# Will this change to a Trainium2 kernel pass its check?

The kernel runs 3 model parts in a row (whispe, codegen350, persimmon) on the 8 cores of one Trainium2 chip. It is written with Tile and Bass and kept as a source tree under src/, which a build step joins into one file. The check builds it, runs it in the instruction-level simulator with the race detector on, and compares the outputs with a reference. The source before the change passes.

## The change

~~~diff
--- a/src/common/sems.py
+++ b/src/common/sems.py
@@ -11,7 +11,7 @@
     rq sw t2 r1 rr vt vtt ve
     sq fa fu bc br be bs bu
     f3 y3
-    sent sent_p0 sent_p1 got0 got1 got20 got21 got22 got23 fin
+    sent sent_p0 sent_p1 got0 got0b got1 got20 got21 got22 got23 fin
 """.split()
 REMOTE = """
     hello
--- a/src/main.py
+++ b/src/main.py
@@ -17,7 +17,8 @@
     nc = tc.nc
     with ExitStack() as stack:
         K = Kit(tc, ins, outs, Arena(nc, stack), Sems(tc))
-        K.y0 = nc.dram_tensor("y0_rows", [768, 1024], BF, addr_space="Shared")
+        K.y0 = nc.dram_tensor("y0_rows", [512, 1024], BF, addr_space="Shared")
+        K.y0b = nc.dram_tensor("y0_last", [256, 1024], BF, addr_space="Shared")
         K.y1 = nc.dram_tensor("y1_rows", [512, 1024], BF, addr_space="Shared")
         K.y2 = [nc.dram_tensor(f"y2_cols{n}", [256, 512], BF, addr_space="Shared") for n in range(4)]
         layers(K)
--- a/src/schedule.py
+++ b/src/schedule.py
@@ -74,7 +74,7 @@
         qkv.keep(K, b, x)
 def whispe_rounds(K):
     A = first.HEADS
-    ahead = {(0, 0): (1, 1), (0, 3): (2, 0), (1, 0): (2, 1)}
+    ahead = {(0, 1): (1, 1), (0, 4): (2, 0), (1, 1): (2, 1)}
     for b in range(3):
         for k in range(6):
             attention.piece(K, A, b, b, k)
@@ -83,11 +83,11 @@
             if (b, k) in ahead:
                 r, T = ahead[b, k]
                 attention.score_half(K, A, r, r, T)
-            if (b, k) in ((0, 4), (1, 2)):
+            if (b, k) in ((0, 5), (1, 3)):
                 if b == 0:
                     K.pe.wait_ge(K.sem.colv, 1)
                 attention.maxima_row(K, A, b + 1, b + 1, bank=7)
-            if (b, k) == (1, 4):
+            if (b, k) == (1, 5):
                 tables.turn(K)
             if (b, k) == (2, 2):
                 oproj.turn(K, 0)
@@ -138,9 +138,9 @@
             quadnorm.combine(K, 3)
             norm2.finish(K, 0)
             fuse.chunk(K, 3)
+    quadnorm.turn(K, 3, 0)
     fuse.chunk(K, 4)
     ffn1.down_first(K, 2)
-    quadnorm.turn(K, 3, 0)
     out1.add(K, 1)
     norm2.read(K, 1)
     pieces1(K, 2)
@@ -154,9 +154,9 @@
         ffn1.deal(K, b, n)
 def codegen(K):
     A = second.HEADS
+    quadnorm.turn(K, 4, 1)
     qkv2.project(K, 0)
     qkv2.take(K, 0)
-    quadnorm.turn(K, 4, 1)
     qkv2.rotate(K, 0)
     qkv2.turn_values(K, 0)
     ffn2.up(K, 0, 0)
@@ -171,21 +171,21 @@
     heads2(K, 1)
     out1.send(K, 0)
     out1.send(K, 1)
-    for pair in range(2):
-        ffn2.up(K, 1, pair)
-        ffn2.gelu(K, 1, pair)
-    K.act.preload_act_table_set("exp_and_others")
+    ffn2.up(K, 1, 0)
+    ffn2.gelu(K, 1, 0)
     qkv2.wait_heads(K)
     attention.score_half(K, A, 3, 1, 0)
+    ffn2.up(K, 1, 1)
+    ffn2.gelu(K, 1, 1)
+    K.act.preload_act_table_set("exp_and_others")
+    attention.score_half(K, A, 3, 1, 1)
     ffn2.up(K, 0, 1, tiles=(0,))
-    attention.score_half(K, A, 3, 1, 1)
+    attention.maxima_row(K, A, 3, 1)
     ffn2.up(K, 0, 1, tiles=(1,))
-    attention.maxima_row(K, A, 3, 1)
-    out1.add(K, 2)
     attention.piece(K, A, 3, 1, 0)
     attention.piece(K, A, 3, 1, 1)
     K.pe.wait_ge(K.sem.ge, 18)
-    K.pe.wait_ge(K.sem.yq, 3)
+    K.pe.wait_ge(K.sem.hs, 5)
     attention.score_half(K, A, 4, 0, 0, banks=(0, 6))
     attention.piece(K, A, 3, 1, 2)
     attention.values(K, A, 3, 1, 0)
@@ -195,12 +195,14 @@
     attention.values(K, A, 3, 1, 2)
     attention.values(K, A, 3, 1, 3)
     ffn2.mixed(K, 1)
+    out1.add(K, 2)
     attention.maxima_row(K, A, 4, 0, bank=0)
     ffn2.down_first(K, 1)
     attention.piece(K, A, 4, 0, 0)
     attention.piece(K, A, 4, 0, 1)
     ffn2.turn_mix(K, 1)
     pieces2(K, 1)
+    K.pool.wait_ge(K.sem.r_p[3][1], exchange.HERE)
     out1.send(K, 2)
     attention.values(K, A, 4, 0, 0)
     attention.values(K, A, 4, 0, 1)
@@ -241,8 +243,7 @@
         if m == 2:
             out2.add(K, 0)
             out2.send(K, 0)
-    K.sp.wait_ge(K.sem.r_h[5], exchange.HERE)
-    landed_rows(K, K.sp, (0, 1, 2), K.sem.got0)
+    landed_rows(K, K.pool, (2,), K.sem.got0b)
     landed_rows(K, K.pool, (3, 4), K.sem.got1)
     for n in range(4):
         for T in range(2):
@@ -273,10 +274,11 @@
     stream.stream(K, first.load("wo0"), loads1.loads(K))
     stream.stream(K, second.load("wq"), loads2.loads(K))
     stream.stream(K, third.load("wu0"), loads3.loads(K))
+    landed_rows(K, K.sp, (0, 1), K.sem.got0)
 def layers(K):
     S, m = K.sem, K.mem
     prelude(K)
-    done = {(S.got0, 1): [K.y0[:, :]], (S.got1, 1): [K.y1[:, :]], **{(S.got2[n], 1): [K.y2[n][:, :]] for n in range(4)}, (S.fin, 2): [*(t[:] for t in m.placed), m.psum[:]]}
+    done = {(S.got0, 1): [K.y0[:, :]], (S.got0b, 1): [K.y0b[:, :]], (S.got1, 1): [K.y1[:, :]], **{(S.got2[n], 1): [K.y2[n][:, :]] for n in range(4)}, (S.fin, 2): [*(t[:] for t in m.placed), m.psum[:]]}
     with K.tc.tile_critical(name="layers", done=done):
         weights(K)
         whispe_heads(K)
@@ -285,7 +287,8 @@
         codegen(K)
         persimmon(K)
         finish(K)
-    K.sp.dma_start(out=K.outs[0][:, :], in_=K.y0[:, :])
+    K.sp.dma_start(out=K.outs[0][0:512, :], in_=K.y0[:, :])
+    K.sp.dma_start(out=K.outs[0][512:768, :], in_=K.y0b[:, :])
     K.sp.dma_start(out=K.outs[1][:, :], in_=K.y1[:, :])
     for n in range(4):
         K.sp.dma_start(out=K.outs[2][:, 512 * n : 512 * n + 512], in_=K.y2[n][:, :])
--- a/src/whispe/out.py
+++ b/src/whispe/out.py
@@ -5,5 +5,5 @@
     K.dve.wait_ge(K.sem.zc, b + 1)
     fold.output_rows(K, b, K.mem.z[:, b, :])
 def send(K, b):
-    fold.send_rows(K, b, K.y0[block(b), :])
+    fold.send_rows(K, b, K.y0[block(b), :] if b < 2 else K.y0b[:, :])
 
~~~

## Review

The diff moves waits, splits the y0 output into two tensors, and reorders attention work in src/schedule.py. What does src/schedule.py show in its first 80 lines?

~~~text
$ cat -n src/schedule.py | sed -n '1,80p'
1	from src.codegen350 import config as second
2	from src.codegen350 import ffn as ffn2
3	from src.codegen350 import loads as loads2
4	from src.codegen350 import norm as norm2
5	from src.codegen350 import out as out2
6	from src.codegen350 import qkv as qkv2
7	from src.codegen350 import tables
8	from src.common import attention, consts, exchange, quadnorm, stream, vectors
9	from src.common.exchange import SENT, SHARED
10	from src.persimmon import config as third
11	from src.persimmon import ffn as ffn3
12	from src.persimmon import fuse
13	from src.persimmon import loads as loads3
14	from src.persimmon import norm as norm3
15	from src.persimmon import out as out3
16	from src.whispe import config as first
17	from src.whispe import ffn as ffn1
18	from src.whispe import loads as loads1
19	from src.whispe import norm_in, oproj, qkv
20	from src.whispe import out as out1
21	def prelude(K):
22	    consts.vectors(K)
23	    consts.units(K)
24	    consts.masks(K)
25	    consts.first_columns(K)
26	def whispe_heads(K):
27	    A = first.HEADS
28	    K.act.preload_act_table_set("exp_and_others")
29	    consts.warm(K, 40, 6)
30	    vectors.quad_tables(K)
31	    K.pe.wait_ge(K.sem.tq4, 2)
32	    stats(K, 0)
33	    for i in (0, 1):
34	        norm_in.normalize(K, i)
35	        norm_in.turn(K, i)
36	    consts.warm(K, 12, 6)
37	    stats(K, 1)
38	    norm_in.gain(K, 0)
39	    for i in (2, 3):
40	        norm_in.normalize(K, i)
41	        norm_in.turn(K, i)
42	    stats(K, 2)
43	    qkv.project(K, 0)
44	    norm_in.gain(K, 1)
45	    keep(K, 0)
46	    for i in (4, 5):
47	        norm_in.normalize(K, i)
48	        norm_in.turn(K, i)
49	    qkv.project(K, 1)
50	    norm_in.gain(K, 2)
51	    keep(K, 1)
52	    qkv.project(K, 2)
53	    keep(K, 2)
54	    exchange.hello(K)
55	    tables.widen(K)
56	    K.pe.wait_ge(K.sem.hev, 20)
57	    K.pe.wait_ge(K.sem.hevv, 4)
58	    K.pe.wait_ge(K.sem.qe, 8)
59	    attention.score_half(K, A, 0, 0, 0)
60	    K.pe.wait_ge(K.sem.qe, 9)
61	    consts.warm(K, 8, 4)
62	    attention.score_half(K, A, 0, 0, 1, banks=(4, 6), after=0)
63	    K.pe.wait_ge(K.sem.mx, 2)
64	    consts.warm(K, 14, 0)
65	    attention.maxima_row(K, A, 0, 0)
66	    attention.score_half(K, A, 1, 1, 0)
67	    vectors.later_vectors(K)
68	    K.pe.wait_ge(K.sem.aug, 12)
69	def stats(K, b):
70	    for i in (2 * b, 2 * b + 1):
71	        norm_in.stats(K, i)
72	def keep(K, b):
73	    for x in range(3):
74	        qkv.keep(K, b, x)
75	def whispe_rounds(K):
76	    A = first.HEADS
77	    ahead = {(0, 0): (1, 1), (0, 3): (2, 0), (1, 0): (2, 1)}
78	    for b in range(3):
79	        for k in range(6):
80	            attention.piece(K, A, b, b, k)
~~~

The second half of src/schedule.py holds codegen. In which order do the old lines put the waits and score halves there?

~~~text
$ cat -n src/schedule.py | sed -n '155,234p'
155	def codegen(K):
156	    A = second.HEADS
157	    qkv2.project(K, 0)
158	    qkv2.take(K, 0)
159	    quadnorm.turn(K, 4, 1)
160	    qkv2.rotate(K, 0)
161	    qkv2.turn_values(K, 0)
162	    ffn2.up(K, 0, 0)
163	    ffn2.gelu(K, 0, 0)
164	    for c in (5, 6, 7):
165	        fuse.chunk(K, c)
166	    K.pool.wait_ge(*quadnorm.arrived(K, 4))
167	    deal1(K, 2)
168	    K.pe.wait_ge(K.sem.rq, 2)
169	    K.pe.wait_ge(K.sem.ve, 1)
170	    consts.warm(K, 16, 2)
171	    heads2(K, 1)
172	    out1.send(K, 0)
173	    out1.send(K, 1)
174	    for pair in range(2):
175	        ffn2.up(K, 1, pair)
176	        ffn2.gelu(K, 1, pair)
177	    K.act.preload_act_table_set("exp_and_others")
178	    qkv2.wait_heads(K)
179	    attention.score_half(K, A, 3, 1, 0)
180	    ffn2.up(K, 0, 1, tiles=(0,))
181	    attention.score_half(K, A, 3, 1, 1)
182	    ffn2.up(K, 0, 1, tiles=(1,))
183	    attention.maxima_row(K, A, 3, 1)
184	    out1.add(K, 2)
185	    attention.piece(K, A, 3, 1, 0)
186	    attention.piece(K, A, 3, 1, 1)
187	    K.pe.wait_ge(K.sem.ge, 18)
188	    K.pe.wait_ge(K.sem.yq, 3)
189	    attention.score_half(K, A, 4, 0, 0, banks=(0, 6))
190	    attention.piece(K, A, 3, 1, 2)
191	    attention.values(K, A, 3, 1, 0)
192	    attention.piece(K, A, 3, 1, 3)
193	    attention.values(K, A, 3, 1, 1)
194	    attention.score_half(K, A, 4, 0, 1, banks=(0, 6))
195	    attention.values(K, A, 3, 1, 2)
196	    attention.values(K, A, 3, 1, 3)
197	    ffn2.mixed(K, 1)
198	    attention.maxima_row(K, A, 4, 0, bank=0)
199	    ffn2.down_first(K, 1)
200	    attention.piece(K, A, 4, 0, 0)
201	    attention.piece(K, A, 4, 0, 1)
202	    ffn2.turn_mix(K, 1)
203	    pieces2(K, 1)
204	    out1.send(K, 2)
205	    attention.values(K, A, 4, 0, 0)
206	    attention.values(K, A, 4, 0, 1)
207	    ffn2.mixed(K, 0)
208	    ffn2.gelu(K, 0, 1)
209	    ffn2.down_first(K, 0)
210	    ffn2.turn_mix(K, 0)
211	    out2.add(K, 1)
212	    norm3.read(K)
213	    for T in range(2):
214	        ffn2.down(K, 0, 0, T)
215	    quadnorm.combine(K, 5)
216	    norm3.finish(K)
217	    ffn2.down(K, 0, 1, 0)
218	    quadnorm.turn(K, 5, 2)
219	    ffn2.down(K, 0, 1, 1)
220	    for n in range(2):
221	        ffn2.deal(K, 0, n)
222	    out2.send(K, 1)
223	def heads2(K, b):
224	    qkv2.project(K, b)
225	    qkv2.take(K, b)
226	    qkv2.rotate(K, b)
227	    qkv2.turn_values(K, b)
228	def pieces2(K, b):
229	    for n in range(2):
230	        for T in range(2):
231	            ffn2.down(K, b, n, T)
232	        ffn2.deal(K, b, n)
233	def persimmon(K):
234	    fuse.bias_rows(K)
~~~

Those lines showed the order of calls but the banks of only some of them. Hazards now named: PSUM banks of moved score halves, the yq to hs wait swap, the later out1.add 2, and both quadnorm.turn moves. The score_half, maxima_row and piece calls bear on the PSUM hazard. Which banks, waits and increments does src/common/attention.py give to each?

~~~text
$ cat -n src/common/attention.py | sed -n '1,80p'
1	from dataclasses import dataclass
2	from src.common.kit import ACT, ALU, AX, BF, block, heads
3	SCALE = 0.125
4	@dataclass(frozen=True)
5	class Attention:
6	    keys: int
7	    causal: bool
8	    piece0: dict
9	    score_banks: tuple
10	    mix_bank: int
11	    def chunks(self, b):
12	        return min(2 * b + 2, self.keys // 128) if self.causal else self.keys // 128
13	    def first(self, b, k):
14	        return max(0, 128 * k - 256 * b) if self.causal else 0
15	def score_half(K, A, r, b, T, banks=None, after=None):
16	    S, m, banks = K.sem, K.mem, banks or A.score_banks
17	    q0 = 256 * b + 128 * T
18	    top = q0 + 128 if A.causal else A.keys
19	    out = [m.bank(banks[h], 2 if A.keys > 512 else 1) for h in range(2)]
20	    K.pe.wait_ge(S.mx, 4 * r + 2 * T if after is None else after)
21	    spans = [(k, min(top, k + 512)) for k in range(0, top, 512)]
22	    for k0, k1 in spans:
23	        for h in range(2):
24	            last = not A.causal and k1 == top
25	            ins = K.pe.matmul(out[h][:, k0:k1], lhsT=m.qn[heads(h), q0 : q0 + 128], rhs=m.kn[heads(h), k0:k1], start=True, stop=not A.causal or k1 < top)
26	            if last:
27	                ins.then_inc(S.sc, 1)
28	    if A.causal:
29	        for h in range(2):
30	            K.pe.matmul(out[h][:, q0:top], lhsT=m.ident[:], rhs=m.mask_qk[:], start=False, stop=True).then_inc(S.sc, 1)
31	    K.dve.wait_ge(S.sc, 4 * r + 2 * T + 2)
32	    width = 1024 if A.keys > 512 else 512
33	    step = (banks[1] - banks[0]) * 512 // width
34	    first = banks[0] * 512 // width
35	    both = m.psum[:].rearrange("q (x k) -> q x k", k=width)[:, first : first + step + 1 : step, 0:top]
36	    K.dve.tensor_reduce(out=m.mcol[:, r % 2, T::2], in_=both, axis=AX.X, op=ALU.max, negate=True).then_inc(S.mx, 2)
37	def maxima_row(K, A, r, b, bank=None):
38	    S, m, n = K.sem, K.mem, A.piece0[r]
39	    out = m.bank(4 + n % 2 if bank is None else bank).bitcast(BF)[64:65, 0:512]
40	    K.pe.wait_ge(S.mx, 4 * r + 4)
41	    if n >= 2 and bank is None:
42	        K.pe.wait_ge(S.ex, n - 1)
43	    for i in range(4):
44	        ins = K.pe.transpose(out[:, 128 * i : 128 * i + 128], m.mcol[:, r % 2, i : i + 1], m.ident[:])
45	    ins.then_inc(S.mr, 1)
46	    K.act.wait_ge(S.mr, r + 1)
47	    K.act.copy(out=m.qa[64:65, :, block(b)], in_=out.rearrange("o (h q) -> o h q", h=2)).then_inc(S.mq, 1)
48	def piece(K, A, r, b, k):
49	    S, m, n, f = K.sem, K.mem, A.piece0[r] + k, A.first(b, k)
50	    bank = m.bank(4 + n % 2)
51	    if k == 0:
52	        K.pe.wait_ge(S.mq, r + 1)
53	    if n >= 2:
54	        K.pe.wait_ge(S.ex, n - 1)
55	    diagonal = A.causal and 128 * k >= 256 * b
56	    K.pe.matmul(bank[:, 0:256], lhsT=m.ident[:], rhs=m.qn[:, 0:256], start=True, stop=True)
57	    for h in range(2):
58	        at = 256 * h + f
59	        ins = K.pe.matmul(bank[:, at : 256 * h + 256], lhsT=m.ka[:, h, 128 * k : 128 * k + 128], rhs=m.qa[:, h, 256 * b + f : 256 * b + 256], start=True, stop=not diagonal)
60	        if diagonal:
61	            ins = K.pe.matmul(bank[:, at : at + 128], lhsT=m.ident[:], rhs=m.mask_kq[:], start=False, stop=True)
62	    ins.then_inc(S.s2, 1)
63	    K.act.wait_ge(S.s2, n + 1)
64	    if n >= 4:
65	        K.act.wait_ge(S.av, n - 3)
66	    both = bank.rearrange("k (h q) -> k h q", h=2)
67	    K.act.activation(out=m.pT[:, n % 4, :, f:256], in_=both[:, :, f:256], func=ACT.Exp, scale=SCALE).then_inc(S.ex, 1)
68	def values(K, A, r, b, k):
69	    S, m, n = K.sem, K.mem, A.piece0[r] + k
70	    bank = m.bank(A.mix_bank)
71	    K.pe.wait_ge(S.ex, n + 1)
72	    if k == 0 and r:
73	        K.pe.wait_ge(S.mix, r)
74	        if r == 4:
75	            K.pe.wait_ge(S.mg, 4)
76	    for T in range(2):
77	        if A.causal and 128 * k >= 256 * b + 128 * (T + 1):
78	            continue
79	        for h in range(2):
80	            ins = K.pe.matmul(
~~~

The diff moves two quadnorm.turn calls in src/schedule.py, one of them at line 159. What banks, waits and counts does src/common/quadnorm.py hold for combine and turn?

~~~text
$ cat -n src/common/quadnorm.py | sed -n '1,80p'
1	from src.common.exchange import HERE, gather
2	from src.common.kit import ALU, BF, EPS
3	DV0 = 12
4	def chain_bank(K, q):
5	    return K.mem.bank(7 if q in (0, 2) else 6)
6	def read(K, q, src):
7	    S, st, mv = K.sem, K.mem.stat[:, q, :], K.mem.mv[:, q, :]
8	    K.dve.bn_stats(out=st, in_=src).then_inc(S.dv, 1)
9	    K.dve.wait_ge(S.dv, DV0 + 4 * q + 1)
10	    K.dve.bn_aggr(out=mv, in_=st).then_inc(S.dv, 1)
11	    K.dve.wait_ge(S.dv, DV0 + 4 * q + 2)
12	    K.dve.scalar_tensor_tensor(out=mv[:, 1:2], in0=mv[:, 0:1], scalar=mv[:, 0:1], in1=mv[:, 1:2], op0=ALU.mult, op1=ALU.add).then_inc(S.cmb, 1)
13	def combine(K, q):
14	    S, m = K.sem, K.mem
15	    K.pe.wait_ge(S.cmb, q + 1)
16	    K.pe.matmul(chain_bank(K, q)[:, 256:258], lhsT=m.quad[:].rearrange("k j t -> k (j t)"), rhs=m.mv[:, q, :], start=True, stop=True).then_inc(S.cmo, 1)
17	def finish(K, q, src, gain=None, bias=None):
18	    S, m = K.sem, K.mem
19	    mom = chain_bank(K, q)[:, 256:258]
20	    cent, out, var, rstd = m.cent[:, q % 2, :], m.hq[:, q % 2, :], m.var[:, q : q + 1], m.rstd[:, q : q + 1]
21	    K.dve.wait_ge(S.cmo, q + 1)
22	    K.dve.tensor_scalar(out=var, in0=mom[:, 0:1], scalar1=mom[:, 0:1], scalar2=mom[:, 1:2], op0=ALU.mult, op1=ALU.subtract).then_inc(S.dv, 1)
23	    K.dve.wait_ge(S.dv, DV0 + 4 * q + 3)
24	    K.dve.tensor_scalar(out=var, in0=var, scalar1=-1.0, scalar2=EPS, op0=ALU.mult, op1=ALU.add).then_inc(S.vr, 1)
25	    K.pool.wait_ge(S.vr, q + 1)
26	    K.pool.tensor_tensor(out=rstd, in0=var, in1=m.half[:], op=ALU.pow).then_inc(S.pw, 1)
27	    if gain is not None:
28	        K.dve.scalar_tensor_tensor(out=cent, in0=src, scalar=mom[:, 0:1], in1=gain, op0=ALU.subtract, op1=ALU.mult).then_inc(S.dv, 1)
29	        K.dve.wait_ge(S.dv, DV0 + 4 * q + 4)
30	    K.dve.wait_ge(S.pw, q + 1)
31	    if q >= 2:
32	        K.dve.wait_ge(S.tq, q - 1)
33	    if gain is not None:
34	        K.dve.scalar_tensor_tensor(out=out, in0=cent, scalar=rstd, in1=bias, op0=ALU.mult, op1=ALU.add).then_inc(S.hq, 1)
35	    else:
36	        K.dve.tensor_scalar(out=out, in0=src, scalar1=mom[:, 0:1], scalar2=rstd, op0=ALU.subtract, op1=ALU.mult).then_inc(S.hq, 1)
37	def turn(K, q, slot):
38	    S, m = K.sem, K.mem
39	    out = chain_bank(K, q).bitcast(BF)[:, 640:896]
40	    K.pe.wait_ge(S.hq, q + 1)
41	    for u in range(2):
42	        t = K.pe.transpose(out[:, 128 * u : 128 * u + 128], m.hq[:, q % 2, u:256:2], m.ident[:])
43	    t.then_inc(S.tq, 1)
44	    K.act.wait_ge(S.tq, q + 1)
45	    K.act.copy(out=m.hT[:, q, :], in_=out).then_inc(S.hs, 1)
46	    K.pool.wait_ge(S.hs, q + 1)
47	    gather(K, m.every[:, slot], m.hT[:, q, :], S.r_h[q])
48	def gathered(K, slot, c):
49	    j, u = divmod(c, 2)
50	    at = 32 * (4 * u + j)
51	    return K.mem.every[:, slot, :, at : at + 32]
52	def arrived(K, q):
53	    return K.sem.r_h[q], HERE
~~~

Lines 4 to 47 of src/common/quadnorm.py put chains 3, 4 and 5 in bank 6. src/whispe/out.py calls fold.output_rows and fold.send_rows per the diff. The later out1.add 2 hangs on fold.output_rows. What waits, banks and counts does src/common/fold.py hold?

~~~text
$ cat -n src/common/fold.py | sed -n '1,80p'
1	from src.common.exchange import HERE, place_rows
2	from src.common.kit import ALU, quarter, rows_of
3	def fold(K, f, slot, at):
4	    S, m, out = K.sem, K.mem, K.mem.bank(6)[:, 0:256]
5	    if f:
6	        K.pe.wait_ge(S.yq, f)
7	        K.pe.wait_ge(S.hs, f + 3 if f < 3 else f + 2)
8	    for j in range(4):
9	        K.pe.matmul(out[rows_of(j)], lhsT=m.ones[at : at + 1, 0:32], rhs=m.bd12[at : at + 1, quarter(j)], start=True, stop=False)
10	    for n in range(2):
11	        K.pe.wait_ge(S.r_p[f][n], HERE)
12	        for T in range(2):
13	            for j in (2 * n, 2 * n + 1):
14	                t = K.pe.matmul(out[rows_of(j)], lhsT=m.sel[:, T, :], rhs=m.pe[:, slot, T, quarter(j)], start=False, stop=T == 1)
15	    t.then_inc(S.fo, 1)
16	def output_rows(K, f, residual):
17	    S, m = K.sem, K.mem
18	    K.dve.wait_ge(S.fo, f + 1)
19	    K.dve.tensor_tensor(out=m.y[:, f, :], in0=m.bank(6)[:, 0:256], in1=residual, op=ALU.add).then_inc(S.yq, 1)
20	def send_rows(K, f, dst):
21	    K.pool.wait_ge(K.sem.yq, f + 1)
22	    place_rows(K, dst, K.mem.y[:, f, :], K.sem.r_y[f])
~~~

Lines 4 to 15 of src/common/fold.py write bank 6 with waits on yq, hs and r_p, and with none on mx, while line 194 of src/schedule.py scores into banks 0 and 6. Does ffn2.mixed supply a wait that covers that DVE read of bank 6?

~~~text
$ cat -n src/codegen350/ffn.py | sed -n '1,80p'
1	from src.codegen350.config import CHUNKS, HEADS, ROUND, load
2	from src.common import ffn, quadnorm
3	from src.common.attention import mix
4	from src.common.kit import BF, halves_first
5	from src.common.stream import landed
6	NUMBER = {(0, 0): 12, (1, 0): 14, (1, 1): 16, (0, 1): 18}
7	GELUS = {0: (14, 20), 1: (16, 18)}
8	def up(K, b, pair, tiles=(0, 1)):
9	    if (b, pair) == (0, 0):
10	        for j in range(4):
11	            K.pe.wait_ge(*landed(K, load(f"wu{j}")))
12	    for e in tiles:
13	        ffn.up(K, NUMBER[b, pair] + e, 2 * pair + e, K.mem.wu2, CHUNKS, lambda c: quadnorm.gathered(K, b, c))
14	def gelu(K, b, pair):
15	    K.act.wait_ge(K.sem.dn, 12)
16	    for e in range(2):
17	        m = 2 * pair + e
18	        ffn.gelu(K, NUMBER[b, pair] + e, K.mem.colb[:, 2 + e, 2 + pair : 3 + pair], K.mem.hid[:, b, m, :])
19	def turn_mix(K, b):
20	    S, m, r = K.sem, K.mem, ROUND[b]
21	    out = m.bank(HEADS.mix_bank).bitcast(BF)[:, 640:896]
22	    K.pe.wait_ge(S.mix, r + 1)
23	    for T in range(2):
24	        ins = K.pe.transpose(out[:, 128 * T : 128 * T + 128], m.mix[:, r, T, :], m.ident[:])
25	    ins.then_inc(S.mt, 1)
26	    K.act.wait_ge(S.mt, r + 1)
27	    K.act.copy(out=halves_first(m.mixT[:, b, :]), in_=out.rearrange("q (s T p) -> q s T p", s=8, T=2)).then_inc(S.mg, 1)
28	def mixed(K, b):
29	    mix(K, HEADS, ROUND[b], b)
30	def terms(K, b):
31	    return [(K.mem.hid[:, b, k, :], K.mem.wd2[:, k, :]) for k in range(4)], [(K.mem.mixT[:, b, :], K.mem.wo2)]
32	def down_first(K, b):
33	    i, hidden = ROUND[b], terms(K, b)[0]
34	    if i == 3:
35	        for name in ("wo", "wd0", "wd1", "wd2", "wd3"):
36	            K.pe.wait_ge(*landed(K, load(name)))
37	    for pair in range(2):
38	        K.pe.wait_ge(K.sem.ge, GELUS[b][pair])
39	        for T in range(2):
40	            ffn.down(K, i, 0, T, hidden[2 * pair : 2 * pair + 2], start=pair == 0, stop=False)
41	def down(K, b, n, T):
42	    S, mem, i = K.sem, K.mem, ROUND[b]
43	    if (n, T) == (0, 0):
44	        K.pe.wait_ge(S.mg, i + 1)
45	    if (i, n, T) == (3, 1, 0):
46	        K.pe.wait_ge(S.ex, 24)
47	    hidden, mixed_rows = terms(K, b)
48	    ffn.down(K, i, n, T, mixed_rows if n == 0 else hidden + mixed_rows, start=n > 0)
49	    sent = [((S.sent_p0, 64), (S.sent_p1, 32))[b]] if n == 0 else []
50	    ffn.keep(K, i, n, T, mem.part[:, b, T, 512 * n : 512 * n + 512], sent)
51	def deal(K, b, n):
52	    S, mem, i, half = K.sem, K.mem, ROUND[b], slice(512 * n, 512 * n + 512)
53	    ffn.deal(K, i, n, mem.pe[:, b, :, half], mem.part[:, b, :, half], S.r_p[i][n], (S.sent_p0, S.sent_p1)[b])
~~~

Bank 6 also depends on values, which line 68 starts. What waits do values and any mix helper in src/common/attention.py put on PE and DVE after the last score half?

~~~text
$ cat -n src/common/attention.py | sed -n '66,130p'
66	    both = bank.rearrange("k (h q) -> k h q", h=2)
67	    K.act.activation(out=m.pT[:, n % 4, :, f:256], in_=both[:, :, f:256], func=ACT.Exp, scale=SCALE).then_inc(S.ex, 1)
68	def values(K, A, r, b, k):
69	    S, m, n = K.sem, K.mem, A.piece0[r] + k
70	    bank = m.bank(A.mix_bank)
71	    K.pe.wait_ge(S.ex, n + 1)
72	    if k == 0 and r:
73	        K.pe.wait_ge(S.mix, r)
74	        if r == 4:
75	            K.pe.wait_ge(S.mg, 4)
76	    for T in range(2):
77	        if A.causal and 128 * k >= 256 * b + 128 * (T + 1):
78	            continue
79	        for h in range(2):
80	            ins = K.pe.matmul(
81	                bank[:, 65 * (2 * T + h) : 65 * (2 * T + h) + 65], lhsT=m.pT[:, n % 4, h, 128 * T : 128 * T + 128], rhs=m.v[:, k, h, :],
82	                start=(k, T, h) == (0, 0, 0), stop=k == A.chunks(b) - 1, skip_group_check=True,
83	            )
84	    ins.then_inc(S.av, 1)
85	def mix(K, A, r, b):
86	    S, m = K.sem, K.mem
87	    rows = m.bank(A.mix_bank)[:, 0:260].rearrange("q (g c) -> q g c", g=4)
88	    K.dve.wait_ge(S.av, A.piece0[r] + A.chunks(b))
89	    K.dve.reciprocal(out=m.rsum[:].unsqueeze(2), in_=rows[:, :, 64:65]).then_inc(S.rs, 1)
90	    K.dve.wait_ge(S.rs, r + 1)
91	    out = m.mix[:, r].rearrange("q T (h c) -> q (T h) c", h=2)
92	    K.dve.tensor_tensor(out=out, in0=rows[:, :, 0:64], in1=m.rsum[:].unsqueeze(2).broadcast_to([128, 4, 64]), op=ALU.mult).then_inc(S.mix, 1)
~~~

The score widths and banks depend on the codegen configuration, and lines 19 to 35 of src/common/attention.py use them. Which keys, causal flag, piece0, score_banks and mix_bank does src/codegen350/config.py set?

~~~text
$ cat -n src/codegen350/config.py | sed -n '1,60p'
1	from src.common.attention import Attention
2	from src.whispe.config import LOADS as BEFORE
3	NAME = "codegen350_"
4	CHUNKS = 8
5	ROUND = {1: 3, 0: 4}
6	HEADS = Attention(keys=512, causal=True, piece0={3: 18, 4: 22}, score_banks=(2, 3), mix_bank=7)
7	LOADS = "wq wk wv wo wu0 wu1 wu2 wu3 wd0 wd1 wd2 wd3".split()
8	Q0 = 9
9	AUG0 = 12
10	def load(name):
11	    return len(BEFORE) + LOADS.index(name)
~~~

Which lines of src/codegen350 take a bank or wait on the PE engine?

~~~text
$ grep -rnE 'bank\(|slot_of|pe\.wait_ge|dve\.wait_ge|act\.wait_ge|pool\.wait_ge' src/codegen350
src/codegen350/norm.py:3:    K.dve.wait_ge(K.sem.yq, b + 1)
src/codegen350/tables.py:5:    K.pool.wait_ge(S.aug, AUG0)
src/codegen350/tables.py:8:        K.pool.wait_ge(S.t2, x + 1)
src/codegen350/tables.py:15:    out = m.bank(7).bitcast(BF)
src/codegen350/tables.py:16:    K.pe.wait_ge(S.t2, 3)
src/codegen350/tables.py:17:    K.pe.wait_ge(S.mq, 3)
src/codegen350/tables.py:23:    K.dve.wait_ge(S.tab, 1)
src/codegen350/ffn.py:11:            K.pe.wait_ge(*landed(K, load(f"wu{j}")))
src/codegen350/ffn.py:15:    K.act.wait_ge(K.sem.dn, 12)
src/codegen350/ffn.py:21:    out = m.bank(HEADS.mix_bank).bitcast(BF)[:, 640:896]
src/codegen350/ffn.py:22:    K.pe.wait_ge(S.mix, r + 1)
src/codegen350/ffn.py:26:    K.act.wait_ge(S.mt, r + 1)
src/codegen350/ffn.py:36:            K.pe.wait_ge(*landed(K, load(name)))
src/codegen350/ffn.py:38:        K.pe.wait_ge(K.sem.ge, GELUS[b][pair])
src/codegen350/ffn.py:44:        K.pe.wait_ge(S.mg, i + 1)
src/codegen350/ffn.py:46:        K.pe.wait_ge(S.ex, 24)
src/codegen350/qkv.py:8:    K.pe.wait_ge(*quadnorm.arrived(K, 3 + b))
src/codegen350/qkv.py:10:        K.pe.wait_ge(S.ea, 6)
src/codegen350/qkv.py:11:        K.pe.wait_ge(S.ev, 6)
src/codegen350/qkv.py:13:        K.pe.wait_ge(S.rq, 2)
src/codegen350/qkv.py:14:        K.pe.wait_ge(S.ve, 1)
src/codegen350/qkv.py:15:    outs = (m.bank(2)[:, 0:256], m.bank(2)[:, 256:512], m.bank(3)[:, 0:256])
src/codegen350/qkv.py:17:        K.pe.wait_ge(*landed(K, load(name)))
src/codegen350/qkv.py:24:        K.act.wait_ge(S.sw, 2)
src/codegen350/qkv.py:25:        K.act.wait_ge(S.t2, T0 + 2)
src/codegen350/qkv.py:26:        K.act.wait_ge(S.vtt, 1)
src/codegen350/qkv.py:28:        K.act.wait_ge(S.q, Q0 + 3 * b + 2)
src/codegen350/qkv.py:29:        K.act.copy(out=m.turn_q[:, x, :], in_=m.bank(2)[:, 256 * x : 256 * x + 256]).then_inc(S.rq, 1)
src/codegen350/qkv.py:30:    K.act.wait_ge(S.q, Q0 + 3 * b + 3)
src/codegen350/qkv.py:31:    K.act.copy(out=m.turn_v[:], in_=m.bank(3)[:, 0:256]).then_inc(S.vt, 1)
src/codegen350/qkv.py:35:        K.pool.wait_ge(S.colv, 2)
src/codegen350/qkv.py:36:        K.dve.wait_ge(S.colv, 2)
src/codegen350/qkv.py:38:        K.pe.wait_ge(S.r1, 2)
src/codegen350/qkv.py:39:        K.pool.wait_ge(S.aug, AUG0 + 4)
src/codegen350/qkv.py:42:        K.pe.wait_ge(S.rq, n + 1)
src/codegen350/qkv.py:43:        K.pe.matmul(m.bank(4 + x)[:, 0:256], lhsT=m.swap[:], rhs=m.turn_q[:, x, :], start=True, stop=True).then_inc(S.sw, 1)
src/codegen350/qkv.py:44:        K.pool.wait_ge(S.rq, n + 1)
src/codegen350/qkv.py:46:        K.dve.wait_ge(S.sw, n + 1)
src/codegen350/qkv.py:47:        K.dve.tensor_tensor(out=m.turn_1[:, x, :], in0=m.bank(4 + x)[:, 0:256], in1=m.sin[:, block(b)], op=ALU.mult).then_inc(S.r1, 1)
src/codegen350/qkv.py:48:        K.dve.wait_ge(S.r1, n + 1)
(50 lines in all)
~~~

Lines 2 to 7 of src/codegen350/config.py make the heads causal, and src/common/attention.py lines 85 to 92 give mix no PE wait, so the mx 20 gap before fold 2 stays open. Does the residual side or any other wait in src/whispe/out.py close it?

~~~text
$ cat -n src/whispe/out.py | sed -n '1,20p'
1	from src.common import fold
2	from src.common.kit import block
3	def add(K, b):
4	    fold.fold(K, b, b, 0)
5	    K.dve.wait_ge(K.sem.zc, b + 1)
6	    fold.output_rows(K, b, K.mem.z[:, b, :])
7	def send(K, b):
8	    fold.send_rows(K, b, K.y0[block(b), :])
~~~

The moved quadnorm.turn 3, 0 now crosses fuse.chunk 4, whose use of banks was not shown. Which banks, engines and waits does src/persimmon/fuse.py use?

~~~text
$ cat -n src/persimmon/fuse.py | sed -n '1,70p'
1	from src.common.kit import ACT, ALU
2	from src.common.stream import landed
3	from src.persimmon.config import load
4	GAIN, BIAS, UP = 8, 16, 4
5	def chunk(K, c):
6	    S, m = K.sem, K.mem
7	    j, u = divmod(c, 2)
8	    K.act.wait_ge(*landed(K, load(f"wu{8 + c}")))
9	    if c >= 2:
10	        K.act.wait_ge(S.fu, c - 1)
11	    tmp = m.tmp3[:, c % 2, :]
12	    K.act.activation(out=tmp, in_=m.wu3[:, 8 + c, :], func=ACT.Copy, scale=m.colb[:, u, GAIN + 4 + j : GAIN + 5 + j]).then_inc(S.fa, 1)
13	    K.dve.wait_ge(*landed(K, load(f"wu{c}")))
14	    if c == 0:
15	        K.dve.wait_ge(S.zp, 3)
16	    K.dve.wait_ge(S.fa, c + 1)
17	    g0 = m.colb[:, u, GAIN + j : GAIN + j + 1]
18	    K.dve.scalar_tensor_tensor(out=m.w3[:, c, :], in0=m.wu3[:, c, :], scalar=g0, in1=tmp, op0=ALU.mult, op1=ALU.add).then_inc(S.fu, 1)
19	def columns(K):
20	    m = K.mem
21	    src = m.colb[:, 0:2, BIAS : BIAS + 8].rearrange("p u r -> p r u").unsqueeze(3).broadcast_to([128, 8, 2, 32])
22	    K.dve.tensor_copy(out=m.bcol[:].rearrange("p (r u) x -> p r u x", u=2), in_=src).then_inc(K.sem.bc, 1)
23	def bias_rows(K):
24	    S, m = K.sem, K.mem
25	    K.pe.wait_ge(S.bc, 1)
26	    K.pe.wait_ge(S.mq, 5)
27	    K.pe.wait_ge(S.ge, 20)
28	    for n in range(2):
29	        for s in range(4):
30	            for g in range(4):
31	                c = 4 * s + g
32	                ins = K.pe.matmul(
33	                    m.bank(n)[32 * g : 32 * g + 32], lhsT=m.bcol[:, c, :], rhs=m.wu3[:, c, 512 * n : 512 * n + 512], start=s == 0, stop=s == 3
34	                )
35	        ins.then_inc(S.br, 1)
36	    for n in range(2):
37	        K.act.wait_ge(S.br, n + 1)
38	        K.act.copy(out=m.brow[:, 512 * n : 512 * n + 512], in_=m.bank(n)).then_inc(S.be, 1)
39	def bias_sum(K):
40	    S, m, out = K.sem, K.mem, K.mem.bank(7)[:, 0:8]
41	    K.pe.wait_ge(S.be, 2)
42	    for t in range(8):
43	        ins = K.pe.matmul(out[:, t : t + 1], lhsT=m.brow[:, 128 * t : 128 * t + 128], rhs=m.ones[:, 0:1], start=True, stop=True)
44	    ins.then_inc(S.bs, 1)
45	    K.dve.wait_ge(S.bs, 1)
46	    up = m.colb[:, 2:4, UP : UP + 4].rearrange("p v r -> p r v")
47	    K.dve.scalar_tensor_tensor(
48	        out=m.bup3[:].rearrange("p (r v) -> p r v", v=2), in0=out.rearrange("p (r v) -> p r v", v=2), scalar=1.0 / 32, in1=up, op0=ALU.mult, op1=ALU.add
49	    ).then_inc(S.bu, 1)
~~~

mx 20 is the mark of the DVE read in question. Which lines over all of src wait on or increment mx, sc or mq?

~~~text
$ grep -rnE '\.(mx|sc|mq)\b' src
src/schedule.py:63:    K.pe.wait_ge(K.sem.mx, 2)
src/common/attention.py:20:    K.pe.wait_ge(S.mx, 4 * r + 2 * T if after is None else after)
src/common/attention.py:27:                ins.then_inc(S.sc, 1)
src/common/attention.py:30:            K.pe.matmul(out[h][:, q0:top], lhsT=m.ident[:], rhs=m.mask_qk[:], start=False, stop=True).then_inc(S.sc, 1)
src/common/attention.py:31:    K.dve.wait_ge(S.sc, 4 * r + 2 * T + 2)
src/common/attention.py:36:    K.dve.tensor_reduce(out=m.mcol[:, r % 2, T::2], in_=both, axis=AX.X, op=ALU.max, negate=True).then_inc(S.mx, 2)
src/common/attention.py:40:    K.pe.wait_ge(S.mx, 4 * r + 4)
src/common/attention.py:47:    K.act.copy(out=m.qa[64:65, :, block(b)], in_=out.rearrange("o (h q) -> o h q", h=2)).then_inc(S.mq, 1)
src/common/attention.py:52:        K.pe.wait_ge(S.mq, r + 1)
src/persimmon/fuse.py:26:    K.pe.wait_ge(S.mq, 5)
src/codegen350/tables.py:17:    K.pe.wait_ge(S.mq, 3)
~~~

fold.fold has no mx wait; the mx grep lists attention.py line 40 as the wait for mx 20. The mx gap in bank 6 remains unclosed by any line read. Does the check report a data race between the fold and the DVE reduce?

## Verdict

1. The change moves out1.add 2 from before both halves of round 4 to after ffn2.mixed 1, before maxima_row 4. It also replaces the PE wait yq 3 by hs 5.
2. Bank 6, first side: hs 5 marks the ACT copy of quadnorm.turn 4 (quadnorm.py 45), which follows fold 1 through yq 2. The score half may therefore enter bank 6.
3. Bank 6, second side: round 4, T = 1 has keys 512 and top = 256, so PE writes columns 0:256 of banks 0 and 6. DVE reads them in attention.py 36 and then raises mx to 20.
4. Before, fold 2 was finished by yq 3 ahead of the score halves of round 4, and PE met mx 20 in maxima_row, line 40, before its next write to bank 6. Now fold 2 writes bank 6, columns 0:256 (fold.py 4 and 9), ahead of that wait. PE meets ex 21 and 22, yq 2, hs 5 and r_p of fold 2; none follows that DVE reduce. mix adds DVE work only. This should fire and weighs most.
5. The turns wait on hq; fuse.chunk (fuse.py 5 to 18) uses no PSUM. Closed.
6. Result: a data race on bank 6.

Forecast: data race.

## The check

~~~text
tile_stack_whispe_codegen350_persimmon.py: 33 modules, 1374 lines
E   concourse.bass_interp.WorkerRaceCondition: Worker process crashed during simulation: 1 (exit code 1), 2 (exit code 1), 3 (exit code 1), 4 (exit code 1), 5 (exit code 1), 6 (exit code 1), 7 (exit code 1), 8 (exit code 1)
E   Worker 1 raised bass_rust.PsumBankConflict: PSUM bank conflict (core 0): DVE READ(banks) and the earlier PE WRITE(banks) both use PSUM bank 6, partitions 0-31, and nothing orders them: the earlier instruction is PE instruction #936 and engine DVE is only synchronized with PE instructions through #929. Two engines may not access one 2048-byte PSUM bank within the same 32-partition quadrant at the same time, reads included and whether or not their bytes overlap (here partitions 0-31 on PE and 0-127 on DVE): the bank is one single-ported RAM per partition and the hardware does not arbitrate. On trn2 the NEFF runs to completion and NRT reports TRAINIUM_NC_ERROR_TYPE_PSUM_COLLISION (NRT_EXEC_COMPLETED_WITH_ERR, code 1004), a colliding read can return corrupted data and a colliding Activation or DVE write is mostly dropped; measured for every pairing of a PE write, an Activation read or write and a DVE read or write in one block, clean across quadrants and across banks. Order the two with a semaphore wait, or put them on different banks. (neuron-cc's scheduler fences such pairs, in a p
E   Prior Instruction I-2113 :  PE Matmult wait:S[hs]>=5 out=[dt.float32@banks_set+3072:[[4096, 32], [1, 256]]] in=[dt.bfloat16@timed_kernel/bd12_135_set:[[1024, 1], [1, 256]], dt.bfloat16@timed_kernel/ones_122_set:[[128, 1], [1, 32]]] start_tensor_calc=True stop_tensor_calc=False tile_size=(32, 32) tile_position=(0, 0)  layer=timed_kernel
E   Current Instruction I-2098 : DVE TensorReduce out=[dt.bfloat16@timed_kernel/mcol_151_set+1:[[8, 128], [2, 2]]] in=[dt.float32@banks_set:[[4096, 128], [3072, 2], [1, 256]]] op=AluOpType.max axis=AxisListType.X negate=True  update:S[mx]+=2 layer=timed_kernel
E   Prior WRITE AP: PhysicalAccessPattern(ap=[[4096, 32], [1, 256]], offset=3072, dtype=dt.float32, dynamic_ap_info=None, memref='banks', memsetref='banks_set', shape_register=None, bass_ap=None)
E   Current READ AP: PhysicalAccessPattern(ap=[[4096, 128], [3072, 2], [1, 256]], offset=0, dtype=dt.float32, dynamic_ap_info=None, memref='banks', memsetref='banks_set', shape_register=None, bass_ap=None)
E   Prior Instruction Traceback:
E     File "test_sim_stack_whispe_codegen350_persimmon.py", line 1161, in test_tile_stack_whispe_codegen350_persimmon
E       _rtest()
E     File "test_sim_stack_whispe_codegen350_persimmon.py", line 867, in test_tile_stack_whispe_codegen350_persimmon
E       _ret = tile_stack_whispe_codegen350_persimmon_kernel(tc, ins, outs)
E     File "src/main.py:24, in tile_stack_whispe_codegen350_persimmon_kernel
E       schedule__layers(K)
E     File "src/schedule.py:287, in schedule__layers
E       schedule__codegen(K)
E     File "src/schedule.py:198, in schedule__codegen
E       whispe_out__add(K, 2)
E     File "src/whispe/out.py:4, in whispe_out__add
E       common_fold__fold(K, b, b, 0)
E     File "src/common/fold.py:9, in common_fold__fold
E       K.pe.matmul(out[common_kit__rows_of(j)], lhsT=m.ones[at : at + 1, 0:32], rhs=m.bd12[at : at + 1, common_kit__quarter(j)], start=True, stop=False)
E   Current Instruction Traceback:
E     File "test_sim_stack_whispe_codegen350_persimmon.py", line 1161, in test_tile_stack_whispe_codegen350_persimmon
E       _rtest()
E     File "test_sim_stack_whispe_codegen350_persimmon.py", line 867, in test_tile_stack_whispe_codegen350_persimmon
E       _ret = tile_stack_whispe_codegen350_persimmon_kernel(tc, ins, outs)
E     File "src/main.py:24, in tile_stack_whispe_codegen350_persimmon_kernel
E       schedule__layers(K)
E     File "src/schedule.py:287, in schedule__layers
E       schedule__codegen(K)
E     File "src/schedule.py:194, in schedule__codegen
E       common_attention__score_half(K, A, 4, 0, 1, banks=(0, 6))
E     File "src/common/attention.py:36, in common_attention__score_half
E       K.dve.tensor_reduce(out=m.mcol[:, r % 2, T::2], in_=both, axis=common_kit__AX.X, op=common_kit__ALU.max, negate=True).then_inc(S.mx, 2)
E   (The other workers' errors are in this exception's `raised`, and on stderr.)
1 failed
~~~

## Finding the cause

The message names the PE matmul of fold 2 at src/common/fold.py line 9 against the DVE reduce of line 36 in attention.py, in bank 6. Which wait does src/whispe/oproj.py put ahead of turn 0?

~~~text
$ cat -n src/whispe/oproj.py | sed -n '1,55p'
1	from src.common import quadnorm
2	from src.common.attention import mix
3	from src.common.exchange import HERE, deal_tokens
4	from src.common.kit import ALU, BF, quarter, rows_of
5	from src.common.stream import landed
6	from src.whispe.config import HEADS, load
7	def deal_mix(K, b):
8	    S, m = K.sem, K.mem
9	    mix(K, HEADS, b, b)
10	    K.pool.wait_ge(S.mix, b + 1)
11	    deal_tokens(K, m.mixg[:, b], m.mix[:, b], S.r_mix[b])
12	def turn(K, b):
13	    S, m = K.sem, K.mem
14	    out = quadnorm.chain_bank(K, b).bitcast(BF)[:, 640:896]
15	    if b == 0:
16	        K.pe.wait_ge(S.colv, 2)
17	    elif b == 1:
18	        K.pe.wait_ge(S.mix, 3)
19	    else:
20	        K.pe.wait_ge(S.hs, 1)
21	    K.pe.wait_ge(S.r_mix[b], HERE)
22	    for s in range(8):
23	        ins = K.pe.transpose(out[:, 32 * s : 32 * s + 32], m.mixg[:, b, s, :], m.ident[0:32, 0:32])
24	    ins.then_inc(S.mt, 1)
25	    K.dve.wait_ge(S.mt, b + 1)
26	    K.dve.tensor_copy(out=m.mixgT[:, b % 2], in_=out.rearrange("p (s t) -> p s t", s=8)).then_inc(S.mg, 1)
27	def project(K, b):
28	    S, m, out = K.sem, K.mem, quadnorm.chain_bank(K, b)[:, 0:256]
29	    if b == 0:
30	        for j in range(4):
31	            K.dve.wait_ge(*landed(K, load(f"xq{j}")))
32	    K.pe.wait_ge(S.mg, b + 1)
33	    for j in range(4):
34	        K.pe.matmul(out[rows_of(j)], lhsT=m.ones[0:1, 0:32], rhs=m.bo1[0:1, quarter(j)], start=True, stop=False)
35	    for s in range(8):
36	        if b == 0 and s % 2 == 0:
37	            K.pe.wait_ge(*landed(K, load(f"wo{s // 2}")))
38	        for j in range(4):
39	            ins = K.pe.matmul(out[rows_of(j)], lhsT=m.mixgT[:, b % 2, s, :], rhs=m.wo1[:, s, quarter(j)], start=False, stop=s == 7)
40	    ins.then_inc(S.zp, 1)
41	    K.dve.wait_ge(S.zp, b + 1)
42	    K.dve.tensor_tensor(out=m.z[:, b, :], in0=out, in1=m.xq[:, b, :], op=ALU.add).then_inc(S.zc, 1)
43	    K.dve.wait_ge(S.zc, b + 1)
44	    quadnorm.read(K, b, m.z[:, b, :])
45	def finish(K, b):
46	    m = K.mem
47	    if b == 0:
48	        K.dve.wait_ge(K.sem.tq4, 2)
49	    quadnorm.finish(K, b, m.z[:, b, :], m.tableq[:, 0, :], m.tableq[:, 1, :])
~~~

The same message puts fold 2 at line 198 of the changed src/schedule.py. Which exact lines now surround the moved out1.add and maxima_row?

~~~text
$ cat -n src/schedule.py | sed -n '170,226p'
170	    consts.warm(K, 16, 2)
171	    heads2(K, 1)
172	    out1.send(K, 0)
173	    out1.send(K, 1)
174	    ffn2.up(K, 1, 0)
175	    ffn2.gelu(K, 1, 0)
176	    qkv2.wait_heads(K)
177	    attention.score_half(K, A, 3, 1, 0)
178	    ffn2.up(K, 1, 1)
179	    ffn2.gelu(K, 1, 1)
180	    K.act.preload_act_table_set("exp_and_others")
181	    attention.score_half(K, A, 3, 1, 1)
182	    ffn2.up(K, 0, 1, tiles=(0,))
183	    attention.maxima_row(K, A, 3, 1)
184	    ffn2.up(K, 0, 1, tiles=(1,))
185	    attention.piece(K, A, 3, 1, 0)
186	    attention.piece(K, A, 3, 1, 1)
187	    K.pe.wait_ge(K.sem.ge, 18)
188	    K.pe.wait_ge(K.sem.hs, 5)
189	    attention.score_half(K, A, 4, 0, 0, banks=(0, 6))
190	    attention.piece(K, A, 3, 1, 2)
191	    attention.values(K, A, 3, 1, 0)
192	    attention.piece(K, A, 3, 1, 3)
193	    attention.values(K, A, 3, 1, 1)
194	    attention.score_half(K, A, 4, 0, 1, banks=(0, 6))
195	    attention.values(K, A, 3, 1, 2)
196	    attention.values(K, A, 3, 1, 3)
197	    ffn2.mixed(K, 1)
198	    out1.add(K, 2)
199	    attention.maxima_row(K, A, 4, 0, bank=0)
200	    ffn2.down_first(K, 1)
201	    attention.piece(K, A, 4, 0, 0)
202	    attention.piece(K, A, 4, 0, 1)
203	    ffn2.turn_mix(K, 1)
204	    pieces2(K, 1)
205	    K.pool.wait_ge(K.sem.r_p[3][1], exchange.HERE)
206	    out1.send(K, 2)
207	    attention.values(K, A, 4, 0, 0)
208	    attention.values(K, A, 4, 0, 1)
209	    ffn2.mixed(K, 0)
210	    ffn2.gelu(K, 0, 1)
211	    ffn2.down_first(K, 0)
212	    ffn2.turn_mix(K, 0)
213	    out2.add(K, 1)
214	    norm3.read(K)
215	    for T in range(2):
216	        ffn2.down(K, 0, 0, T)
217	    quadnorm.combine(K, 5)
218	    norm3.finish(K)
219	    ffn2.down(K, 0, 1, 0)
220	    quadnorm.turn(K, 5, 2)
221	    ffn2.down(K, 0, 1, 1)
222	    for n in range(2):
223	        ffn2.deal(K, 0, n)
224	    out2.send(K, 1)
225	def heads2(K, b):
226	    qkv2.project(K, b)
~~~

The printed output gives a message of worker 1 and lists eight crashed workers. Which raises, with which bank and engines, does check.log hold?

~~~text
$ grep -rnE 'raised|Race|Conflict' check.log
461:E   concourse.bass_interp.WorkerRaceCondition: Worker process crashed during simulation: 1 (exit code 1), 2 (exit code 1), 3 (exit code 1), 4 (exit code 1), 5 (exit code 1), 6 (exit code 1), 7 (exit code 1), 8 (exit code 1)
462:E   Worker 1 raised bass_rust.PsumBankConflict: PSUM bank conflict (core 0): DVE READ(banks) and the earlier PE WRITE(banks) both use PSUM bank 6, partitions 0-31, and nothing orders them: the earlier instruction is PE instruction #936 and engine DVE is only synchronized with PE instructions through #929. Two engin
500:E   (The other workers' errors are in this exception's `raised`, and on stderr.)
~~~

The one conflict message shown from check.log, that of worker 1, names bank 6 with PE #936 and DVE synced to #929, and line 16 of src/whispe/oproj.py makes turn 0 wait for colv 2. Does placing out1.add 2 behind maxima_row of round 4 order fold 2 after the DVE reduce?

The message names two accesses to PSUM bank 6: the PE matmul of fold 2 (src/common/fold.py line 9, from src/schedule.py line 198) and the DVE TensorReduce of score_half 4, 0, 1 (src/common/attention.py line 36, from src/schedule.py line 194). The reduce only raises mx to 20 when done. Between the two on PE, the values wait for ex 21 and 22 and fold 2 waits for yq 2 and hs 5; none follows the reduce. The wait for mx 20 stands in maxima_row, line 199, one line too late. The change set this off by moving out1.add 2 from before the pieces of round 3 to line 198. The cure is to put it after maxima_row, whose wait precedes the fold on PE.

~~~diff
--- a/src/schedule.py
+++ b/src/schedule.py
@@ -195,8 +195,8 @@
     attention.values(K, A, 3, 1, 2)
     attention.values(K, A, 3, 1, 3)
     ffn2.mixed(K, 1)
+    attention.maxima_row(K, A, 4, 0, bank=0)
     out1.add(K, 2)
-    attention.maxima_row(K, A, 4, 0, bank=0)
     ffn2.down_first(K, 1)
     attention.piece(K, A, 4, 0, 0)
     attention.piece(K, A, 4, 0, 1)
~~~

The kernel likely passes: maxima_row makes PE wait for mx 20, so fold 2 writes bank 6 after the DVE reduce, and the order of DVE work stays unchanged. A remaining risk is the landing of y0 and y0b, whose old r_h 5 wait was not explained by any line read.

~~~text
tile_stack_whispe_codegen350_persimmon.py: 33 modules, 1374 lines
Relative error of output 0 in the simulator: 3.332e-03
Relative error of output 1 in the simulator: 4.743e-03
Relative error of output 2 in the simulator: 5.691e-03
1 passed
~~~

The fix was run again with one part left out at a time (lines of the changed kernel):
- src/schedule.py:198: needed; without it: E   concourse.bass_interp.WorkerRaceCondition: Worker process crashed during simulation: 1 (exit code 1), 2 (exit code 1), 3 (exit code 1), 4 (exit code 1), 5 (exit code 1), 6 (exit code 1), 7 (exit c
- src/schedule.py:199: needed; without it: E   concourse.bass_interp.WorkerRaceCondition: Worker process crashed during simulation: 1 (exit code 1), 2 (exit code 1), 3 (exit code 1), 4 (exit code 1), 5 (exit code 1), 6 (exit code 1), 7 (exit c

## Why

The change moved out1.add 2 in src/schedule.py from before score_half 4, 0, 0 to after score_half 4, 0, 1, still ahead of maxima_row 4. Fold 2 (src/common/fold.py line 9) then wrote PSUM bank 6 on PE with nothing ordering it after the DVE reduce of that bank (src/common/attention.py line 36). PE's wait for mx 20, which that reduce raises, stood in maxima_row, after the fold. The check raised PsumBankConflict on these two instructions; with out1.add 2 put behind maxima_row 4, it passed.

In these runs, bank 6 held with fold 2 ahead of round 4's score halves and a PE wait for yq 3 between them (the source), and with fold 2 behind the mx 20 wait (the fix); it failed with fold 2 between the second half and that wait.

Read before the verdict: src/schedule.py:1-80, src/schedule.py:155-234, src/common/attention.py:1-80, src/common/quadnorm.py:1-80, src/common/fold.py:1-80, src/codegen350/ffn.py:1-80, src/common/attention.py:66-130, src/codegen350/config.py:1-60, src/whispe/out.py:1-20, src/persimmon/fuse.py:1-70.
